# Will this change to a Trainium2 kernel pass its check?

The kernel runs 3 model parts in a row (pythia, gemma, granited) on the 8 cores of one Trainium2 chip. It is written with Tile and Bass and kept as a source tree under src/, which a build step joins into one file. The check builds it, runs it in the instruction-level simulator with the race detector on, and compares the outputs with a reference. The source before the change passes.

## The change

~~~diff
--- a/src/common/plan.py
+++ b/src/common/plan.py
@@ -67,7 +67,7 @@
     },
     "gemma": {
         "xT": (0, 1, 6), "k": (2,), "v": (3,), "rot": (7,), "q": (4, 5), "scores": (6,), "probs": (1,), "mix": (7,),
-        "gain": (2,), "warm": (4, 5, 5, 5), "row": (1,), "y": (2, 3), "mean_y": (0,), "mean_x": (6,), "x1T": (0, 7),
+        "gain": (2,), "warm": (3, 4, 5, 5, 5), "row": (1,), "y": (2, 3), "mean_y": (0,), "mean_x": (6,), "x1T": (0, 7),
         "r2": (6,), "unit": (4, 5, 2, 3), "unit_relay": (2, 3, 4, 5, 0, 1), "down": (6, 7), "mean_z": (0,),
     },
     "granited": {"s": (6,), "kt": (5, 0), "mm": (1, 2, 3), "small": (4,)},
--- a/src/gemma/down.py
+++ b/src/gemma/down.py
@@ -10,7 +10,12 @@
 ORDER = [(r, g, j) for some in (range(6), (6, 7)) for g in range(NG) for r in some for j in range(3)]
 def product(k, t):
     z = k.bank("down", [P, COLS])
-    accumulate(k.nc, z[:], [(k.hid[t, g][:, r, j, :], k.w_down[9 * r + 3 * g + j]) for r, g, j in ORDER])
+    pairs = [(k.hid[t, g][:, r, j, :], k.w_down[9 * r + 3 * g + j]) for r, g, j in ORDER]
+    first = len(ORDER) // 3 if t > 1 else len(ORDER)
+    accumulate(k.nc, z[:], pairs[:first], last=first == len(ORDER))
+    if t > 1:
+        finish(k, t - 2)
+        accumulate(k.nc, z[:], pairs[first:], first=False)
     my_share(k, t, "z", z[:])
     k.last_part = times(k.nc, k.zg[t % 2][:], z[:], k.g_m2[:])
 def finish(k, t):
@@ -32,11 +37,10 @@
     for t in range(NT):
         product(k, t)
         share(k, t, "z")
-        if t:
-            finish(k, t - 1)
-        else:
+        if t == 0:
             k.ex_hid.settle()
         yield
+    finish(k, NT - 2)
 def finish_last(k):
     finish(k, NT - 1)
 
--- a/src/gemma/heads.py
+++ b/src/gemma/heads.py
@@ -1,7 +1,7 @@
 from src.common.base import ACTF, P
 from src.common.exchange import open_block
 from src.common.handover import own_columns
-from src.common.matmul import accumulate, transposed
+from src.common.matmul import accumulate, keep_warm, transposed
 from src.common.order import run
 from src.common.softmax import exp_rows, masked_shift, scale_rows
 from src.gemma.config import CAP, COLS, NT, SCORE
@@ -17,6 +17,8 @@
     for g, engine in enumerate(("dve", "act", "dve")):
         transpose_x(k, 0, (g,), engine)
     input_stats(k, 0)
+def warm_up(k):
+    keep_warm(k, k.consts.ident, 20, P)
 def first_pair(k):
     for g, engine in enumerate(("dve", "act", "dve")):
         transpose_x(k, 1, (g,), engine)
--- a/src/schedule.py
+++ b/src/schedule.py
@@ -4,7 +4,7 @@
 from src.gemma import plan as gemma_plan
 from src.gemma.down import down, finish_last, next_rows, store_tile
 from src.gemma.gate_up import later_groups
-from src.gemma.heads import attention, first_pair, first_tile, k_and_v, open_kv, second_pair
+from src.gemma.heads import attention, first_pair, first_tile, k_and_v, open_kv, second_pair, warm_up
 from src.gemma.middle import first_group, output_projections
 from src.granited import loads as granited_loads
 from src.granited import plan as granited_plan
@@ -39,6 +39,7 @@
     k.loads.advance()
     open_kv(k)
     first_tile(k)
+    warm_up(k)
     run(parts)
     first_pair(k)
     k.loads.advance()
@@ -66,9 +67,9 @@
     run(tiles, 1)
     run(steps)
     k.loads.advance(g.last_part)
-    store_tile(g, 1)
     run(tiles)
     k.loads.advance(g.last_part)
+    store_tile(g, 1)
     take_input(k, next_rows(g))
     k.behind_send[0, "mix"] = [lambda: finish_last(g)]
     k.behind_send[0, "x"], k.behind_send[1, "mix"] = [lambda: store_tile(g, 2)], [lambda: store_tile(g, 3)]
~~~

## Review

The diff moves finish(k, t - 2) inside product, between two accumulate calls of one group on the bank "down", and delays store_tile(g, 1). This read of src/gemma/down.py, the file of the second hunk, asks which tiles finish and store_tile read and write, and which of them alternate on t % 2.

~~~text
$ cat -n src/gemma/down.py | sed -n '1,75p'
1	from src.common.base import F32, P
2	from src.common.exchange import open_block, row_halves
3	from src.common.handover import store
4	from src.common.matmul import accumulate
5	from src.common.vector import add_scaled, times
6	from src.gemma.config import COLS, D, NG, NT
7	from src.gemma.consts import row_gain
8	from src.gemma.oproj import my_share, scale, share
9	from src.gemma.plan import allocate_down
10	ORDER = [(r, g, j) for some in (range(6), (6, 7)) for g in range(NG) for r in some for j in range(3)]
11	def product(k, t):
12	    z = k.bank("down", [P, COLS])
13	    accumulate(k.nc, z[:], [(k.hid[t, g][:, r, j, :], k.w_down[9 * r + 3 * g + j]) for r, g, j in ORDER])
14	    my_share(k, t, "z", z[:])
15	    k.last_part = times(k.nc, k.zg[t % 2][:], z[:], k.g_m2[:])
16	def finish(k, t):
17	    add_scaled(k.nc, k.out_mine[t][:], k.zg[t % 2][:], scale(k, t, "z"), k.x1[:, t, :])
18	    rows = k.out_rows[t]
19	    if t:
20	        k.ex_out.root(rows, k.out_mine[t][:], lambda rank: rows[:, rank, :])
21	    else:
22	        k.ex_out.all_gather(row_halves(lambda rank, part: rows[part, rank, :], k.out_mine[t]), rows, 32)
23	def store_tile(k, t):
24	    store(k, k.nc.sync, slice(P * t, P * t + P), slice(0, D), k.out_rows[t][:].rearrange("p r c -> p (r c)"))
25	def next_rows(k):
26	    return k.out_rows[0][0:32].rearrange("p r c -> p (r c)")[:, 0:2048]
27	def down(k):
28	    allocate_down(k)
29	    k.map.free("xs")
30	    k.g_m2 = row_gain(k, k.map.tile("xs", "g_m2", [P, COLS], F32), 1)
31	    k.ex_out = open_block(k, "gemma_out", [k.rows["z"], *k.out_rows], 2 * NT, 6)
32	    for t in range(NT):
33	        product(k, t)
34	        share(k, t, "z")
35	        if t:
36	            finish(k, t - 1)
37	        else:
38	            k.ex_hid.settle()
39	        yield
40	def finish_last(k):
41	    finish(k, NT - 1)
~~~

The read showed k.zg[t % 2] alternating on two tiles (lines 15 and 17), and k.rows["z"] shared by one exchange block (line 31). With finish moved to t - 2 inside product, share for t + 1 runs before scale for t, as it did before (lines 32 to 36). This grep asks where share, scale, my_share and the rows and mean_z behind them stand.

~~~text
$ grep -rnE 'def (my_share|share|scale|run|accumulate|keep_warm|bank|open_block|root|all_gather|settle|store|take_input)\b|rows\[|\.zg\b|mean_z|"warm"|out_rows|out_mine|behind_send' src
src/pythia/loads.py:10:    return [whole(a, rows[:, 0:SPLIT]), whole(b, rows[:, SPLIT:])]
src/pythia/loads.py:17:    return [whole(tile, rows[:, a:b, :]) for (a, b), tile in zip(UP_STEPS, k.w_up)]
src/pythia/loads.py:29:    full = [whole(t, rows[bass.ds(own + j * P, P), :]) for j, t in enumerate((a, b))]
src/pythia/loads.py:30:    return [*full, Load([rest], [(dst, rows[bass.ds(at, REST), :]) for dst, at in ends])]
src/schedule.py:73:    k.behind_send[0, "mix"] = [lambda: finish_last(g)]
src/schedule.py:74:    k.behind_send[0, "x"], k.behind_send[1, "mix"] = [lambda: store_tile(g, 2)], [lambda: store_tile(g, 3)]
src/gemma/down.py:15:    k.last_part = times(k.nc, k.zg[t % 2][:], z[:], k.g_m2[:])
src/gemma/down.py:17:    add_scaled(k.nc, k.out_mine[t][:], k.zg[t % 2][:], scale(k, t, "z"), k.x1[:, t, :])
src/gemma/down.py:18:    rows = k.out_rows[t]
src/gemma/down.py:20:        k.ex_out.root(rows, k.out_mine[t][:], lambda rank: rows[:, rank, :])
src/gemma/down.py:22:        k.ex_out.all_gather(row_halves(lambda rank, part: rows[part, rank, :], k.out_mine[t]), rows, 32)
src/gemma/down.py:24:    store(k, k.nc.sync, slice(P * t, P * t + P), slice(0, D), k.out_rows[t][:].rearrange("p r c -> p (r c)"))
src/gemma/down.py:26:    return k.out_rows[0][0:32].rearrange("p r c -> p (r c)")[:, 0:2048]
src/gemma/down.py:31:    k.ex_out = open_block(k, "gemma_out", [k.rows["z"], *k.out_rows], 2 * NT, 6)
src/gemma/plan.py:82:    k.out_rows = m.tiles("out", "out_rows", NT, [P, N_CORES, COLS])
src/gemma/plan.py:83:    k.out_mine = m.tiles("mine", "out_mine", NT, [P, COLS])
src/gemma/plan.py:84:    k.zg = m.tiles("mine", "zg", 2, [P, COLS], F32)
src/gemma/plan.py:85:    k.row["z"], k.rows["z"] = m.tile("mine", "row_z", [P, P], F32), m.tile("mine", "rows_z", [P, P], F32)
src/gemma/loads.py:43:        loads.append(whole(w, rows[n]))
src/gemma/oproj.py:7:def my_share(k, t, n, values):
src/gemma/oproj.py:10:def share(k, t, n):
src/gemma/oproj.py:17:    block.everyone(k.rows[n][32 * t : 32 * t + 8, :], row, "R p q -> S (R p) q")
src/gemma/oproj.py:23:def scale(k, t, n):
src/gemma/oproj.py:26:    nc.tensor.matmul(ps[:], k.rows[n][eight, :], k.consts.ones32[eight, 0:1], start=True, stop=True)
src/common/handover.py:3:def store(k, queue, rows, cols, tile):
src/common/handover.py:6:    k.nc.scalar.copy(dst, rows[:, bass.ds(k.rank(k.nc.scalar) * width, width)])
src/common/reduce.py:19:    def share(self, mine, rows, first):
src/common/reduce.py:21:        place = lambda rank, part: rows[part, first + w * rank : first + w * rank + w]
src/common/arena.py:15:    def bank(self, n, shape, dtype=F32, name="ps"):
src/common/arena.py:47:    def bank(self, use, shape, dtype=F32):
src/common/order.py:7:def run(steps, count=None):
src/common/order.py:20:    def run(self, n=None):
src/common/plan.py:64:        "warm": (3,), "ga": (6,), "rot": (2,), "norm": (4, 5, 6, 7), "norm3": (6, 7, 6), "qkv": (0, 1, 2, 3, 4, 5),
src/common/plan.py:70:        "gain": (2,), "warm": (4, 5, 5, 5), "row": (1,), "y": (2, 3), "mean_y": (0,), "mean_x": (6,), "x1T": (0, 7),
src/common/plan.py:71:        "r2": (6,), "unit": (4, 5, 2, 3), "unit_relay": (2, 3, 4, 5, 0, 1), "down": (6, 7), "mean_z": (0,),
src/common/matmul.py:2:def accumulate(nc, out, pairs, first=True, last=True, **how):
src/common/matmul.py:27:        k.nc.tensor.matmul(ps[:, i, :], rows[:, i, :], k.consts.ident[square, square], start=True, stop=True)
src/common/matmul.py:32:def keep_warm(k, zeros, n, cols=512):
src/common/matmul.py:33:    ps = k.bank("warm", [P, cols])
src/common/exchange.py:8:def open_block(k, name, outs, arrivals, lanes, pile=False):
(55 lines in all)
~~~

The grep showed that oproj.py lines 17 and 26 index rows by tile (32 * t on line 17), out_rows and out_mine hold NT tiles, and src/common/arena.py defines bank twice, on line 15 by n and on line 47 by use. This read of src/common/arena.py asks how bank steps through a list such as "warm".

~~~text
$ cat -n src/common/arena.py | sed -n '1,75p'
1	from src.common.base import BF16, BYTES, F32
2	from src.common.plan import ALIGN, BANKS, REGIONS, check
3	BANK_BYTES = 2048
4	def tile_bytes(shape, dtype):
5	    size = BYTES[dtype]
6	    for n in shape[1:]:
7	        size *= n
8	    return (size + ALIGN - 1) // ALIGN * ALIGN
9	def by_slice(steps, tiles):
10	    return [(tile, i) for (a, b), tile in zip(steps, tiles) for i in range(b - a)]
11	class Arena:
12	    def __init__(self, sbuf, psum):
13	        check()
14	        self.sbuf, self.psum, self.made = sbuf, psum, 0
15	    def bank(self, n, shape, dtype=F32, name="ps"):
16	        self.made += 1
17	        return self.psum.tile(list(shape), dtype, name=f"{name}_{self.made}", offset=n * BANK_BYTES)
18	class Map:
19	    def __init__(self, arena, layer):
20	        self.arena, self.regions, self.banks = arena, REGIONS[layer], BANKS.get(layer, {})
21	        self.used, self.turns = dict.fromkeys(self.regions, 0), {}
22	        self.calls = dict.fromkeys(self.banks, 0)
23	    def _reserve(self, region, name, size):
24	        start, room = self.regions[region]
25	        at = self.used[region]
26	        assert at + size <= room, (region, name, at, size, room)
27	        self.used[region] = at + size
28	        return start + at
29	    def tile(self, region, name, shape, dtype=BF16):
30	        at = self._reserve(region, name, tile_bytes(shape, dtype))
31	        return self.arena.sbuf.tile(list(shape), dtype, name=name, offset=at)
32	    def tiles(self, region, name, n, shape, dtype=BF16):
33	        return [self.tile(region, f"{name}{i}", shape, dtype) for i in range(n)]
34	    def turn(self, region, name, shape, dtype=BF16, n=2):
35	        size = tile_bytes(shape, dtype)
36	        if (region, name) not in self.turns:
37	            self.turns[region, name] = [self._reserve(region, name, n * size), size, 0]
38	        at, room, count = ring = self.turns[region, name]
39	        assert size <= room, (region, name, size, room)
40	        ring[2] += 1
41	        return self.arena.sbuf.tile(list(shape), dtype, name=name, offset=at + count % n * room)
42	    def free(self, *regions):
43	        for region in regions:
44	            self.used[region] = 0
45	            for key in [k for k in self.turns if k[0] == region]:
46	                del self.turns[key]
47	    def bank(self, use, shape, dtype=F32):
48	        banks = self.banks[use]
49	        n = banks[self.calls[use] % len(banks)]
50	        self.calls[use] += 1
51	        return self.arena.bank(n, shape, dtype, use)
~~~

The grep placed accumulate at line 2 and keep_warm at line 32 of src/common/matmul.py. This read asks how accumulate sets start and stop when first or last is False, and which bank and operands keep_warm takes.

~~~text
$ cat -n src/common/matmul.py | sed -n '1,45p'
1	from src.common.base import BF16, P
2	def accumulate(nc, out, pairs, first=True, last=True, **how):
3	    pairs = list(pairs)
4	    for n, (stationary, moving) in enumerate(pairs):
5	        ins = nc.tensor.matmul(
6	            out, stationary, moving, start=first and n == 0, stop=last and n == len(pairs) - 1, **how
7	        )
8	    return ins
9	def accumulating(nc, out, pairs, pauses=()):
10	    pairs = list(pairs)
11	    for n, (stationary, moving) in enumerate(pairs):
12	        nc.tensor.matmul(out, stationary, moving, start=n == 0, stop=n == len(pairs) - 1)
13	        if n in pauses:
14	            yield
15	def blockwise(nc, out, stationary, moving, first, last):
16	    return nc.tensor.matmul(out, stationary, moving, start=first, stop=last, skip_group_check=True)
17	def transposes(nc, outs, sources, ident):
18	    for out, source in zip(outs, sources, strict=True):
19	        ins = nc.tensor.transpose(out, source, ident)
20	    return ins
21	def transposed(k, use, shape, sources, ident=None):
22	    ps = k.bank(use, shape, BF16)
23	    transposes(k.nc, [ps[:, i, :] for i in range(shape[1])], sources, k.consts.ident[:] if ident is None else ident)
24	    return ps
25	def rows_to_columns(k, ps, rows, square):
26	    for i in range(rows.shape[1]):
27	        k.nc.tensor.matmul(ps[:, i, :], rows[:, i, :], k.consts.ident[square, square], start=True, stop=True)
28	def row_to_all(k, ps, row):
29	    k.nc.tensor.matmul(ps, k.consts.ones_row[:], row, start=True, stop=True)
30	def copy(nc, engine, out, source):
31	    return nc.vector.tensor_copy(out, source) if engine == "dve" else nc.scalar.copy(out, source)
32	def keep_warm(k, zeros, n, cols=512):
33	    ps = k.bank("warm", [P, cols])
34	    for _ in range(n):
35	        k.nc.tensor.matmul(ps[:], zeros[:, 0:P], zeros[:, 0:cols], start=True, stop=True)
~~~

The reads showed that arena.py line 49 steps through a list by its call count and that keep_warm takes the next "warm" bank; accumulate keeps the group open for last=False. The new call takes bank 3, also the "v" bank of plan.py's diff. This read of src/schedule.py, a hunk's file, asks in which order open_kv, warm_up, down, finish and store_tile are issued.

~~~text
$ cat -n src/schedule.py | sed -n '26,85p'
26	    k.loads.advance()
27	    up_beside_attention(k)
28	    up_rest(k)
29	    return k
30	def pythia_to_gemma(program, p, ins, out):
31	    parts = pythia_down(p)
32	    run(parts, 1)
33	    k = gemma_plan.begin(program, ins, out)
34	    k.loads = gemma_loads.batches(k)
35	    k.loads.advance()
36	    run(parts, 1)
37	    k.x = p.y
38	    gemma_plan.allocate_attention(k)
39	    k.loads.advance()
40	    open_kv(k)
41	    first_tile(k)
42	    run(parts)
43	    first_pair(k)
44	    k.loads.advance()
45	    k_and_v(k)
46	    p.sums.settle()
47	    second_pair(k)
48	    return k
49	def gemma_stages(k):
50	    last = attention(k)
51	    output_projections(k, last)
52	    first_group(k)
53	def gemma_to_granited(program, g, ins, out):
54	    k = granited_plan.begin(program, ins, out)
55	    k.loads, k.keys_relay = granited_loads.batches(k), Relay(k, "keys", ("pe", "dve", "act"))
56	    load_small(k)
57	    later_groups(g)
58	    tiles, steps = down(g), prepare(k)
59	    run(tiles, 1)
60	    k.loads.advance(g.last_part)
61	    run(steps, 1)
62	    run(tiles, 1)
63	    run(steps, 1)
64	    k.loads.advance(g.last_part)
65	    store_tile(g, 0)
66	    run(tiles, 1)
67	    run(steps)
68	    k.loads.advance(g.last_part)
69	    store_tile(g, 1)
70	    run(tiles)
71	    k.loads.advance(g.last_part)
72	    take_input(k, next_rows(g))
73	    k.behind_send[0, "mix"] = [lambda: finish_last(g)]
74	    k.behind_send[0, "x"], k.behind_send[1, "mix"] = [lambda: store_tile(g, 2)], [lambda: store_tile(g, 3)]
75	    behind_attention(k, 0, first_attention(k))
76	    g.ex_out.settle()
77	    return k
78	def schedule(program, ins, outs):
79	    p = pythia_stages(program, ins["pythia"], outs[0])
80	    g = pythia_to_gemma(program, p, ins["gemma"], outs[1])
81	    gemma_stages(g)
82	    r = gemma_to_granited(program, g, ins["granited"], outs[2])
83	    for n in range(1, LAYERS):
84	        layer(r, n)
85	    for block in (r.ex, r.ex_rows):
~~~

Lines 32 to 35 of matmul.py showed that keep_warm takes one bank per call. This read of src/gemma/heads.py, a hunk's file, asks whether the "v" tile is already live when warm_up takes bank 3.

~~~text
$ cat -n src/gemma/heads.py | sed -n '1,75p'
1	from src.common.base import ACTF, P
2	from src.common.exchange import open_block
3	from src.common.handover import own_columns
4	from src.common.matmul import accumulate, transposed
5	from src.common.order import run
6	from src.common.softmax import exp_rows, masked_shift, scale_rows
7	from src.gemma.config import CAP, COLS, NT, SCORE
8	from src.gemma.consts import make_mask, one_plus
9	from src.gemma.qkv import (
10	    input_scale, input_stats, project_k, project_q, project_v, rotary_tables, rotate_k, transpose_x,
11	)
12	def open_kv(k):
13	    k.ex_kv = open_block(k, "gemma_kv", [*k.k_raw, *k.v], 4, 4)
14	def first_tile(k):
15	    k.nc.scalar.preload_act_table_set("exp_and_others")
16	    one_plus(k, k.ga, k.ga_raw[:])
17	    for g, engine in enumerate(("dve", "act", "dve")):
18	        transpose_x(k, 0, (g,), engine)
19	    input_stats(k, 0)
20	def first_pair(k):
21	    for g, engine in enumerate(("dve", "act", "dve")):
22	        transpose_x(k, 1, (g,), engine)
23	    input_stats(k, 1)
24	    input_scale(k, 0)
25	def k_and_v(k):
26	    run(project_k(k, 0))
27	    k.rot0, k.rot1 = rotary_tables(k, 0), rotary_tables(k, 1)
28	    run(k.rot0, 1)
29	    run(project_v(k, 0))
30	def second_pair(k):
31	    for t in (2, 3):
32	        transpose_x(k, t, (0, 1), "dve")
33	        transpose_x(k, t, (2,), "act")
34	        if t == 2:
35	            run(k.rot0)
36	    input_stats(k, 2)
37	    input_stats(k, 3)
38	    for t in range(NT):
39	        own_columns(k, k.xs[:, t, :], k.x[t], COLS)
40	    k.consts.build("ones_row", "ones32", "ident32")
41	    rotate_k(k, 0)
42	    run(project_k(k, 1))
43	    input_scale(k, 1)
44	    run(project_v(k, 1))
45	    run(k.rot1, 1)
46	def attend(k, t):
47	    nc, first = k.nc, max(t - 2, 0)
48	    keys = list(range(first, t + 1))
49	    n = P * len(keys)
50	    s = k.bank("scores", [P, n])
51	    for u in sorted({j // 2 for j in keys}):
52	        mine = [j for j in keys if j // 2 == u]
53	        lo, hi = mine[0], mine[-1] + 1
54	        cols = slice(P * (lo % 2), P * (lo % 2) + P * (hi - lo))
55	        pairs = [(k.qT[t][:, h, :], k.kT[u][:, h, cols]) for h in range(2)]
56	        accumulate(nc, s[:, P * (lo - first) : P * (hi - first)], pairs)
57	    b = k.att[t % 2]
58	    th, p, st = b["th"][:, 0:n], b["p"][:, 0:n], b["st"]
59	    nc.scalar.activation(out=th, in_=s[:], func=ACTF.Tanh, scale=SCORE)
60	    mask = k.mask[:, 3 - len(keys) :, :].rearrange("p a b -> p (a b)")
61	    masked_shift(nc, th, st[:, 0:1], th, mask, CAP)
62	    exp_rows(nc, p, th, st[:, 0:1], negated=True, total=st[:, 1:2])
63	    scale_rows(nc, p, p, st[:, 2:3], st[:, 1:2])
64	    yield
65	    ps = transposed(k, "probs", [P, len(keys), P], [p[:, P * i : P * i + P] for i in range(len(keys))])
66	    pT = b["pT"][:, 0:n].rearrange("p (a b) -> p a b", b=P)
67	    nc.vector.tensor_copy(pT, ps[:])
68	    yield
69	    mix = k.bank("mix", [P, 2, P])
70	    for h in range(2):
71	        accumulate(nc, mix[:, h, :], [(k.v[j // 2][:, h, j % 2, :], pT[:, i, :]) for i, j in enumerate(keys)])
72	    nc.scalar.copy(k.mix[t][:], mix[:])
73	    k.ex_mix.everyone(k.mixT[t][:], k.mix[t][:], "R p h q -> S p R h q")
74	def attention(k):
75	    k.nc.vector.memset(k.zeros[:], 0.0)
~~~

Line 49 of arena.py makes the bank depend on the number of earlier calls for the same use. With the list lengthened from four to five entries, a later wrap would shift. This grep asks for each place in src that calls keep_warm or warm_up or allocates the "down", "mean_z" or "v" banks, and for where settle, root and everyone are defined.

~~~text
$ grep -rnE 'keep_warm|warm_up|"(down|mean_z|v|k|warm|mean_)"|def (root|settle|everyone|all_gather|send|lane)|mean_|NT = ' src
src/pythia/down.py:22:    banks = [k.bank("down", [P, CW]) for _ in range(2)]
src/pythia/down.py:32:    k.down_relay = Relay(k, "down", ("pe", "act"))
src/pythia/config.py:3:NT = T // P
src/pythia/head.py:2:from src.common.matmul import keep_warm
src/pythia/head.py:13:    keep_warm(k, k.mask, n, T - P)
src/pythia/plan.py:12:    k.v = m.tile("att", "v", [P, NT, HC, HD + 1])
src/gemma/down.py:12:    z = k.bank("down", [P, COLS])
src/gemma/config.py:3:NT = 4
src/gemma/consts.py:3:from src.common.matmul import keep_warm, row_to_all
src/gemma/consts.py:20:    keep_warm(k, k.zeros, n, 256)
src/gemma/plan.py:27:    k.v = m.tiles("qkv", "v", 2, [P, 2, 2, P])
src/gemma/qkv.py:36:    ps = k.bank("k", [P, 256])
src/gemma/qkv.py:46:    ps = k.bank("v", [P, 2, P])
src/gemma/gate_up.py:60:def send_hidden(k, g, t, n):
src/gemma/oproj.py:25:    ps = k.bank("mean_" + n, [P, 1])
src/common/reduce.py:6:    def send(self, part):
src/common/reduce.py:36:    def send(self, part):
src/common/plan.py:64:        "warm": (3,), "ga": (6,), "rot": (2,), "norm": (4, 5, 6, 7), "norm3": (6, 7, 6), "qkv": (0, 1, 2, 3, 4, 5),
src/common/plan.py:66:        "up": (4, 5, 0, 1), "down": (0, 1, 2, 3), "sums": (4, 5),
src/common/plan.py:69:        "xT": (0, 1, 6), "k": (2,), "v": (3,), "rot": (7,), "q": (4, 5), "scores": (6,), "probs": (1,), "mix": (7,),
src/common/plan.py:70:        "gain": (2,), "warm": (4, 5, 5, 5), "row": (1,), "y": (2, 3), "mean_y": (0,), "mean_x": (6,), "x1T": (0, 7),
src/common/plan.py:71:        "r2": (6,), "unit": (4, 5, 2, 3), "unit_relay": (2, 3, 4, 5, 0, 1), "down": (6, 7), "mean_z": (0,),
src/common/matmul.py:32:def keep_warm(k, zeros, n, cols=512):
src/common/matmul.py:33:    ps = k.bank("warm", [P, cols])
src/common/exchange.py:37:    def settle_oldest(self):
src/common/exchange.py:44:    def settle(self, keep=0):
src/common/exchange.py:63:    def everyone(self, dst, src, pattern):
src/common/exchange.py:84:    def root(self, dst, src, slot):
src/common/exchange.py:86:        def sends(rank, chip):
src/common/exchange.py:91:        def sends(rank, chip):
src/common/exchange.py:95:    def all_gather(self, halves, landing, packets):
src/granited/norm.py:32:def mean_square(k, parts, spread):
src/granited/mlp.py:7:from src.granited.norm import gram, mean_square, rstd, scaled_input, small
src/granited/mlp.py:22:    gu, ms = gate_up(k, xg, of(k, l, "wgu0", "wgu1", "wgu2", "wgu3"), lambda: mean_square(k, parts, spread))
src/granited/attention.py:8:from src.granited.norm import gram, mean_square, rstd, scaled_input, small
src/granited/attention.py:46:    ps, ms = qkv_matmuls(k, xg, wq, wkv, lambda: mean_square(k, parts, c["ones"][:]))
~~~

Product 2 now runs finish 0, yet store_tile(g, 0) stays at schedule.py line 65, before the third run(tiles, 1) on line 66. Hazards: (a) that copy reads out_rows[0] too early; (b) warm bank 3 meets pythia "down" (0 to 3) or "v"; (c) the longer warm list wraps; (d) finish inside an open group. What does open_block do with out_rows, and how are arrivals ordered?

~~~text
$ cat -n src/common/exchange.py | sed -n '1,80p'
1	import concourse.bass as bass
2	from src.common.base import GROUP, N_CORES
3	from src.common.routes import BY_XOR, TO_ROOT, arms, engines, route
4	RING = 59
5	class Exchange:
6	    def __init__(self, tc):
7	        self.tc, self.blocks = tc, []
8	def open_block(k, name, outs, arrivals, lanes, pile=False):
9	    blocks = k.exchange.blocks
10	    blocks.append(Block(k.exchange.tc, name, outs, arrivals, lanes, pile, first=not blocks))
11	    return blocks[-1]
12	class Block:
13	    def __init__(self, tc, name, outs, arrivals, lanes, pile, first):
14	        self.tc, self.pile = tc, pile
15	        n = RING if first else arrivals + lanes
16	        self.block = tc.collective(replica_groups=GROUP, shared_outs=[o[:] for o in outs], sems=n, stream=name)
17	        self.cc = self.block.__enter__()
18	        slots = list(self.cc.sems)[n - arrivals - lanes :]
19	        self.arrivals, self.lanes = slots[:arrivals], slots[arrivals:]
20	        self.unread = []
21	        self.expected = {}
22	    def arrival(self):
23	        sem = self.arrivals.pop(0)
24	        self.expected[id(sem)] = 0
25	        return sem
26	    def landed(self, sem, acquire):
27	        return self.cc.wait_inc(sem, self.expected.pop(id(sem)), acquire=[a[:] for a in acquire])
28	    def turn(self):
29	        self.lanes.append(self.lanes.pop(0))
30	    def _lane(self):
31	        lane = self.lanes[0]
32	        if not self.pile:
33	            self.turn()
34	            while any(u[0] is lane for u in self.unread):
35	                self.settle_oldest()
36	        return lane
37	    def settle_oldest(self):
38	        lane = self.unread[0][0]
39	        mine = [u for u in self.unread if u[0] is lane]
40	        self.unread = [u for u in self.unread if u[0] is not lane]
41	        count = sum(u[1] for u in mine)
42	        sources = [source for u in mine for source in u[2]]
43	        self.cc.wait_inc(lane, count, acquire_for_writing=sources, block_collective=True)
44	    def settle(self, keep=0):
45	        while len(self.unread) > keep:
46	            self.settle_oldest()
47	    def release(self, tile):
48	        while any(source.tensor.name == tile[:].tensor.name for u in self.unread for source in u[2]):
49	            self.settle_oldest()
50	    def _sent(self, lane, count, sources):
51	        if self.block is not None:
52	            self.block.__exit__(None, None, None)
53	            self.block = None
54	        self.unread.append((lane, count, sources))
55	    def broadcast(self, dst, src, to=None, **pattern):
56	        arrived, lane = to or self.arrivals.pop(0), self._lane()
57	        inc = self.cc.remote_dma_broadcast_einops(dst, src, remote_sem=arrived, local_sem=lane, **pattern)
58	        self._sent(lane, self.tc.nc.gpsimd.remote_dma_broadcast_local_sem_inc, [src])
59	        if to is None:
60	            self.cc.wait_inc(arrived, inc, acquire=[dst])
61	        else:
62	            self.expected[id(to)] += inc
63	    def everyone(self, dst, src, pattern):
64	        self.broadcast(dst, src, repeat=pattern)
65	    def direct(self, sends, landing, packets=None):
66	        arrived, lane = self.arrivals.pop(0), self._lane()
67	        due, sent = [], set()
68	        for rank, chip in arms(self.tc):
69	            due = due or arriving(sends, chip)
70	            mine = [(route(chip[rank], chip[to], mask), chip[to], dst, src) for to, mask, dst, src in sends(rank, chip)]
71	            self.cc.remote_dma_fused([transfer(*one, arrived, packets) for one in mine], local_sem=lane)
72	            sent.add(sum(engines(mask) for mask, *_ in mine))
73	            if len(set(due)) > 1 and due[rank]:
74	                self.cc.wait_inc(arrived, due[rank], acquire=[landing[:]])
75	        (count,) = sent
76	        self._sent(lane, count, [src for *_, src in mine])
77	        if len(set(due)) == 1:
78	            self.cc.wait_inc(arrived, due[0], acquire=[landing[:]])
79	    def to_mate(self, dst, src, landing):
80	        self.direct(lambda rank, chip: [(rank ^ 1, None, dst(rank), src(rank))], landing)
~~~

Lines 16 and 74 to 78 of exchange.py showed that open_block hands out_rows to tc.collective as shared_outs and that direct announces arrivals by a wait_inc that names the landing in acquire; all_gather itself lay past the end. Hazard (a) then turns on Tile: does a read of a shared_outs tile before its acquire get refused, pass as unwritten, or wait?

~~~text
$ grep -rnE 'shared_outs|acquire=|acquire:|[Uu]ninitiali[sz]ed|never written|not been written|before (it is|being) written|without (a )?(writer|write|release)' lib/concourse
(library or docs, not printed)
~~~

The grep showed a setting check_uninitialized_reads in lib/concourse/timeline_sim.py line 176 and, in square_exchange.py and mesh.py, acquire described as what orders consumers; the definition was not among the lines. Hazard (a) now asks whose bytes out_rows[0] holds. This read of src/common/plan.py asks where gemma's "out" region lies and who lay there earlier.

~~~text
$ cat -n src/common/plan.py | sed -n '1,80p'
1	SBUF_BYTES = 212480
2	ALIGN = 32
3	def stack(at, **sizes):
4	    out = {}
5	    for name, size in sizes.items():
6	        assert size % ALIGN == 0, (name, size)
7	        out[name] = (at, size)
8	        at += size
9	    assert at <= SBUF_BYTES, (out, at)
10	    return out
11	REGIONS = {
12	    "shared": stack(210688, shared=1792),
13	    "pythia": {
14	        **stack(0, wup=51200, hmT=20480, head=89600),
15	        **stack(161280, att=28960, hid=10240, mix=3072, early=4480, late=2656),
16	        **stack(0, res=10560, part0=5120),
17	        **stack(16384, y=20480),
18	        **stack(64512, part1=5120, spare=4096),
19	        **stack(94720, dn=66560, recv=20480, sum=7680),
20	    },
21	    "gemma": {
22	        **stack(36864, w_qkv=18432, xT0=9216, xT1=9216, wo=9216, wr=9216, w0=24576, qkv=18432, mixT=16384, q=8192),
23	        **stack(184320, low=5920, att=12384),
24	        **stack(0, hid3=18432, hid0=18432, hid2=18432, hid1=18432),
25	        **stack(116736, h2=18432, w1=24576, w2=24576),
26	        **stack(190240, x1T=4096, mlp=8288, tok=928, first=2176, xs=2304, x1=2656),
27	        **stack(135168, down1=8064),
28	        **stack(159744, out=18432),
29	        **stack(82944, mine=5632),
30	    },
31	    "granited": {
32	        **stack(116736, kv_raw=4096, kv=4096, s0=8192, small=2048),
33	        **stack(143360, s1=8192, s2=8192),
34	        **stack(18432, s3=8192, s4=8192),
35	        **stack(55296, s5=8192, s6=8192),
36	        **stack(36864, s7=8192, s8=8192),
37	        **stack(73728, s9=8192),
38	        **stack(92160, s10=8192, s11=8192, s12=8192),
39	        **stack(135168, s13=8192),
40	        **stack(0, act=6144, xm=2048, gain=2048, recv2=3968, xt=1024),
41	        **stack(178176, recv=6144, const=18304),
42	        **stack(184320, gain_rows=4096),
43	        **stack(82944, rows=4096),
44	    },
45	}
46	LIVE = (
47	    "pythia: wup hmT head att hid mix early late",
48	    "pythia: wup hmT dn att hid mix early late",
49	    "pythia: res part0 y part1 spare dn recv sum hid mix late, gemma: w_qkv wo wr first",
50	    "pythia: res part0 y part1 spare recv sum late, gemma: w_qkv first xT0 wo wr w0 qkv mixT q att xs",
51	    "pythia: y, gemma: w_qkv first xT0 xT1 wo wr w0 qkv mixT q low att xs",
52	    "gemma: wo wr w0 h2 mixT low x1T mlp tok first xs x1 w2",
53	    "gemma: hid3 hid0 hid2 hid1 wo wr w0 h2 w1 w2 low x1T mlp tok first xs x1, shared: shared",
54	    "gemma: hid0 hid1 hid2 hid3 wo w0 down1 out mine tok first xs x1, granited: kv_raw kv s0 small s1 s2 const recv",
55	    "gemma: hid1 hid2 hid3 wo w0 down1 out mine tok first xs x1, granited: kv_raw kv s0 small s1 s2 s3 s4 const recv",
56	    "gemma: hid2 hid3 wo w0 down1 out mine tok first xs x1, granited: kv_raw kv s0 small s1 s2 s3 s4 s5 s6 const recv",
57	    "gemma: hid3 wo w0 down1 out mine tok first xs x1,"
58	    "granited: kv_raw kv s0 small s1 s2 s3 s4 s5 s6 s7 s8 const recv",
59	    "gemma: out mine tok first xs x1, granited: kv_raw kv s0 small s1 s2 s3 s4 s5 s6 s7 s8 s9 s10 s11 s12 s13 const"
60	    " recv act xm gain recv2 xt, shared: shared",
61	)
62	BANKS = {
63	    "pythia": {
64	        "warm": (3,), "ga": (6,), "rot": (2,), "norm": (4, 5, 6, 7), "norm3": (6, 7, 6), "qkv": (0, 1, 2, 3, 4, 5),
65	        "qkt": (0, 1, 5, 6), "scores": (2,), "probs": (3,), "values": (7,), "mix": (6,), "bup": (6,),
66	        "up": (4, 5, 0, 1), "down": (0, 1, 2, 3), "sums": (4, 5),
67	    },
68	    "gemma": {
69	        "xT": (0, 1, 6), "k": (2,), "v": (3,), "rot": (7,), "q": (4, 5), "scores": (6,), "probs": (1,), "mix": (7,),
70	        "gain": (2,), "warm": (4, 5, 5, 5), "row": (1,), "y": (2, 3), "mean_y": (0,), "mean_x": (6,), "x1T": (0, 7),
71	        "r2": (6,), "unit": (4, 5, 2, 3), "unit_relay": (2, 3, 4, 5, 0, 1), "down": (6, 7), "mean_z": (0,),
72	    },
73	    "granited": {"s": (6,), "kt": (5, 0), "mm": (1, 2, 3), "small": (4,)},
74	}
75	def check():
76	    for line in LIVE:
77	        used = []
78	        for part in line.split(","):
79	            layer, names = part.strip().split(":")
80	            used += [(*REGIONS[layer][name], f"{layer} {name}") for name in names.split()]
~~~

Lines 25 and 28 showed w2 at 159744 (116736 + 18432 + 24576) and out at the same 159744: an early read of out_rows[0] meets old w2 bytes or untagged ones. Hazard (b) is next: line 66 gives pythia "down" banks 0 to 3. This read of src/pythia/down.py asks when its bank 3 is filled and read relative to its yields, given warm_up before run(parts).

~~~text
$ cat -n src/pythia/down.py | sed -n '1,75p'
1	from src.common.base import N_CORES, P
2	from src.common.matmul import accumulate
3	from src.common.relay import Relay, bank_pipeline
4	from src.pythia.attention import owns_rest
5	from src.pythia.config import CW, NF, NT
6	from src.pythia.sums import add_and_share, last_residual, open_sums, residuals, store_rows, sum_last
7	def down_matmuls(k, ps, i, c0, w):
8	    nc = k.nc
9	    ts, cs = slice(i * P, (i + 1) * P), slice(c0, c0 + w)
10	    pairs = [(k.mixT[:, j, ts], k.w_o[j][:, cs]) for j in range(2)]
11	    pairs += [(k.hid[f][:, ts], k.w_down[f][:, cs]) for f in range(NF)]
12	    accumulate(nc, ps, pairs[:-1], last=False)
13	    for arm in nc.tensor.switch_core_id(n=128):
14	        if owns_rest(arm.logical % N_CORES, i):
15	            accumulate(nc, ps, [(k.mixR[:, ts], k.w_o[2][:, cs])], first=False, last=False)
16	    return accumulate(nc, ps, pairs[-1:], first=False)
17	def down_group(k, n, g, part):
18	    chunks = [(a, CW) for a in range(0, g.n * CW, CW)]
19	    if g is k.groups[-1]:
20	        a, w = chunks.pop()
21	        chunks += [(a, w // 2), (a + w // 2, w // 2)]
22	    banks = [k.bank("down", [P, CW]) for _ in range(2)]
23	    steps = [
24	        (
25	            lambda ps, a=a, w=w: down_matmuls(k, ps[:, 0:w], g.i, g.c0 + a, w), "act",
26	            lambda ps, a=a, w=w: k.nc.scalar.copy(part[:, a : a + w], ps[:, 0:w]), [part] * (a == chunks[-1][0]),
27	        )
28	        for a, w in chunks
29	    ]
30	    bank_pipeline(k.down_relay, f"down{n}", steps, banks, [*k.w_down, *k.w_o, k.mixT, k.mixR, *k.hid])
31	def down(k):
32	    k.down_relay = Relay(k, "down", ("pe", "act"))
33	    k.rest_block.settle()
34	    open_sums(k)
35	    residuals(k)
36	    last_residual(k)
37	    yield
38	    parts = []
39	    for n, g in enumerate(k.groups):
40	        region = f"part{min(n, NT - 1) % 2}"
41	        if n in (2, 3):
42	            k.sums.release(parts[n - 2])
43	            k.map.free(region)
44	        parts.append(k.map.tile(region, f"parts{n}", [P, g.n * CW]))
45	        down_group(k, n, g, parts[n])
46	        g.sums.send(parts[n])
47	        if n:
48	            add_and_share(k, k.groups[n - 1])
49	        if n > 1:
50	            store_rows(k, n - 2)
51	    yield
52	    sum_last(k)
53	    store_rows(k, NT - 1)
~~~

Lines 37 to 53 of pythia/down.py put the "down" banks before the second yield, so (b) closes against pythia "down"; "v" comes with k_and_v, schedule.py line 45. Line 176 of timeline_sim.py named the setting check_uninitialized_reads, so what does lib/concourse/bass_interp.py, listed beside it, say of unwritten or stale reads and of races?

~~~text
$ grep -rnE '[Uu]ninit|[Ss]tale|[Uu]nwritten|another tensor|poison|[Rr]ace detect|detect_race|shadow' lib/concourse/bass_interp.py
(library or docs, not printed)
~~~

The last lines named poison fills and a race detector in bass_interp.py, but did not show the rule for a read of stale SBUF, so the label of the failure stays likely; the wrong order itself was read. Still open are the later callers of the "warm" list and the opened group around finish. Does the early copy of out_rows[0] fail as a bad read?

## Verdict

1. The change moves finish(t - 2) into product(t), adds a "warm" call, and moves store_tile(g, 1) behind run(tiles).
2. Before: down.py lines 32 to 39 ran finish(0) in pass 1, before its yield. schedule.py lines 59 and 62 ran passes 0 and 1, so store_tile(g, 0) on line 65 followed the all_gather into out_rows[0].
3. Now finish(0) lies in product(2), reached by line 66. The diff leaves store_tile(g, 0) on line 65, so its read of out_rows[0] (store, handover.py line 3) is issued before all_gather and before wait_inc with acquire=[landing] (exchange.py lines 74 to 78).
4. Region out starts at 159744 (plan.py line 28), where w2 starts too (line 25: 116736 + 18432 + 24576). The copy therefore meets unwritten out_rows[0] or old w2 bytes. This weighs most; bad read is likely, with a data race against the later remote writes as the alternative.
5. zg: product(2) runs finish(0) before times rewrites zg[0]; program order is kept. Exchange order stays share 0, share 1, finish 0, share 2.
6. Warm bank 3: pythia "down" is issued before its second yield (down.py line 51), and "v" comes in k_and_v (schedule.py line 45). Lane waits there were not read.
7. Open: how many later calls use the "warm" list, and a scale matmul in bank 0 inside the open group in bank 6 or 7.

Forecast: bad read.

## The check

~~~text
tile_stack_pythia_gemma_granited.py: 50 modules, 2488 lines
E   concourse.bass_interp.WorkerFailure: Worker process crashed during simulation: 1 (exit code 1)
E   Worker 1 raised RuntimeError: Attempt to read data for sbuf tensor out_rows0_10513 (id: 399) accessed memory that's potentially conflicting with
E     - w_gate2_9191 (debug: Some(OpDebugInfo(OpDebugInfoData { op_name: None, tensorizer_id: None, filename: Some("tile_stack_pythia_gemma_granited.py"), lineno: Some(133), bass_funcname: Some("common_arena__Map.tile"), kernel_name: Some("test_tile_stack_pythia_gemma_granited:timed_kernel"), 
E    [len(self.mem_ids) = 565]
E   caused by RuntimeError: in instruction I-10797: OpDebugInfo(OpDebugInfoData { op_name: None, tensorizer_id: None, filename: Some("tile_stack_pythia_gemma_granited.py"), lineno: Some(539), bass_funcname: Some("common_handover__store"), kernel_name: Some("test_tile_stack_pythia_gemma_granited:timed_kernel"), 
1 failed
~~~

## Finding the cause

The answer was yes: worker 1 raised in common_handover__store on out_rows0, where w_gate2's bytes still lay. Since the order of schedule.py decides this, the look is at the changed gemma_to_granited: where do store_tile(g, 0), run(tiles, 1), run(steps) and the advances now stand, and which of them follows finish 0 in the third pass?

~~~text
$ cat -n src/schedule.py | sed -n '53,82p'
53	    first_group(k)
54	def gemma_to_granited(program, g, ins, out):
55	    k = granited_plan.begin(program, ins, out)
56	    k.loads, k.keys_relay = granited_loads.batches(k), Relay(k, "keys", ("pe", "dve", "act"))
57	    load_small(k)
58	    later_groups(g)
59	    tiles, steps = down(g), prepare(k)
60	    run(tiles, 1)
61	    k.loads.advance(g.last_part)
62	    run(steps, 1)
63	    run(tiles, 1)
64	    run(steps, 1)
65	    k.loads.advance(g.last_part)
66	    store_tile(g, 0)
67	    run(tiles, 1)
68	    run(steps)
69	    k.loads.advance(g.last_part)
70	    run(tiles)
71	    k.loads.advance(g.last_part)
72	    store_tile(g, 1)
73	    take_input(k, next_rows(g))
74	    k.behind_send[0, "mix"] = [lambda: finish_last(g)]
75	    k.behind_send[0, "x"], k.behind_send[1, "mix"] = [lambda: store_tile(g, 2)], [lambda: store_tile(g, 3)]
76	    behind_attention(k, 0, first_attention(k))
77	    g.ex_out.settle()
78	    return k
79	def schedule(program, ins, outs):
80	    p = pythia_stages(program, ins["pythia"], outs[0])
81	    g = pythia_to_gemma(program, p, ins["gemma"], outs[1])
82	    gemma_stages(g)
~~~

The failing instruction comes from store in handover.py, of which only lines 3 and 6 were printed. This read of src/common/handover.py asks which engine copies out_rows[t], into which buffer, and on which queue the result leaves, so that moving the call can be weighed.

~~~text
$ cat -n src/common/handover.py | sed -n '1,40p'
1	import concourse.bass as bass
2	from src.common.base import N_CORES
3	def store(k, queue, rows, cols, tile):
4	    queue.dma_start(out=k.out[rows, cols], in_=tile, cond=k.rank(queue) == 0)
5	def own_columns(k, dst, rows, width):
6	    k.nc.scalar.copy(dst, rows[:, bass.ds(k.rank(k.nc.scalar) * width, width)])
7	def share_tokens(block, rows, mine):
8	    block.everyone(rows, mine, "R a c -> S (R a) c")
~~~

How many calls use gemma's "warm" list stayed open before the run, and what prepare's steps do between the passes was not read. This grep over src asks for the callers of the function around consts.py line 20, for prepare, and for each use of last_part.

~~~text
$ grep -rnE 'def prepare|prepare\(|consts import|warm|last_part|def advance|def take_input' src
src/pythia/head.py:2:from src.common.matmul import keep_warm
src/pythia/head.py:4:from src.pythia.consts import attn_gains, early_consts, late_consts, mlp_gains, spread_rotary
src/pythia/head.py:12:def warm(k, n):
src/pythia/head.py:13:    keep_warm(k, k.mask, n, T - P)
src/pythia/head.py:31:    warm(k, 6)
src/pythia/head.py:36:    warm(k, 11)
src/pythia/head.py:55:    warm(k, 4)
src/pythia/consts.py:2:from src.common.consts import hide
src/pythia/second.py:4:from src.pythia.consts import up_bias
src/schedule.py:7:from src.gemma.heads import attention, first_pair, first_tile, k_and_v, open_kv, second_pair, warm_up
src/schedule.py:12:from src.granited.consts import load_small
src/schedule.py:42:    warm_up(k)
src/schedule.py:59:    tiles, steps = down(g), prepare(k)
src/schedule.py:61:    k.loads.advance(g.last_part)
src/schedule.py:65:    k.loads.advance(g.last_part)
src/schedule.py:69:    k.loads.advance(g.last_part)
src/schedule.py:71:    k.loads.advance(g.last_part)
src/gemma/down.py:7:from src.gemma.consts import row_gain
src/gemma/down.py:20:    k.last_part = times(k.nc, k.zg[t % 2][:], z[:], k.g_m2[:])
src/gemma/consts.py:2:from src.common.consts import hide
src/gemma/consts.py:3:from src.common.matmul import keep_warm, row_to_all
src/gemma/consts.py:19:def warm(k, n):
src/gemma/consts.py:20:    keep_warm(k, k.zeros, n, 256)
src/gemma/middle.py:5:from src.gemma.consts import column_gains, row_gain, warm
src/gemma/middle.py:13:    warm(k, 14)
src/gemma/middle.py:26:    warm(k, 10)
src/gemma/middle.py:34:    warm(k, 12)
src/gemma/middle.py:37:    warm(k, 8)
src/gemma/heads.py:4:from src.common.matmul import accumulate, keep_warm, transposed
src/gemma/heads.py:8:from src.gemma.consts import make_mask, one_plus
src/gemma/heads.py:20:def warm_up(k):
src/gemma/heads.py:21:    keep_warm(k, k.consts.ident, 20, P)
src/common/layer.py:2:from src.common.consts import Constants
src/common/stream.py:39:    def advance(self, after=None):
src/common/plan.py:64:        "warm": (3,), "ga": (6,), "rot": (2,), "norm": (4, 5, 6, 7), "norm3": (6, 7, 6), "qkv": (0, 1, 2, 3, 4, 5),
src/common/plan.py:70:        "gain": (2,), "warm": (3, 4, 5, 5, 5), "row": (1,), "y": (2, 3), "mean_y": (0,), "mean_x": (6,), "x1T": (0, 7),
src/common/matmul.py:32:def keep_warm(k, zeros, n, cols=512):
src/common/matmul.py:33:    ps = k.bank("warm", [P, cols])
src/granited/layers.py:6:from src.granited.consts import (
src/granited/layers.py:16:def prepare(k):
(41 lines in all)
~~~

Line 4 of handover.py showed that store is a dma_start under cond rank 0; the scalar copy on line 6 belongs to own_columns. schedule.py line 66 stores tile 0 before the third pass on line 67, which holds finish 0. middle.py calls warm four times, matching the four entries left after bank 3. Does moving that one store let the check pass?

The message names a read of out_rows0 in store, while its bytes were last written through w_gate2. store is a dma_start on the sync queue (handover.py line 4, rank 0 only), which agrees with worker 1 raising. Region out begins at 159744, as w2 does (plan.py lines 25 and 28). The change moved finish(k, 0), whose all_gather fills out_rows[0], from pass 1 of down to product(k, 2). schedule.py lines 60, 63 and 67 run passes 0, 1 and 2, so store_tile(g, 0) on line 66 is issued between passes 1 and 2, before that all_gather and its acquire. The change delayed store_tile(g, 1) but left store_tile(g, 0) in place.

~~~diff
--- a/src/schedule.py
+++ b/src/schedule.py
@@ -63,10 +63,10 @@
     run(tiles, 1)
     run(steps, 1)
     k.loads.advance(g.last_part)
-    store_tile(g, 0)
     run(tiles, 1)
     run(steps)
     k.loads.advance(g.last_part)
+    store_tile(g, 0)
     run(tiles)
     k.loads.advance(g.last_part)
     store_tile(g, 1)
~~~

The store of tile 0 is now issued after finish(k, 0) in pass 2, so the read of out_rows0 likely waits for the arrival and the message goes away. The check likely passes; the scale matmul inside the open down group is the remaining risk.

~~~text
tile_stack_pythia_gemma_granited.py: 50 modules, 2488 lines
Relative error of output 0 in the simulator: 3.905e-03
Relative error of output 1 in the simulator: 6.765e-03
Relative error of output 2 in the simulator: 7.911e-03
1 passed
~~~

The fix was run again with one part left out at a time (lines of the changed kernel):
- src/schedule.py:66: needed; without it: E   concourse.bass_interp.WorkerFailure: Worker process crashed during simulation: 1 (exit code 1)
- src/schedule.py:70: needed; without it: E   AssertionError: relative error 5.230110e-01 > 2e-2 in output 1

## Why

The change moves finish(k, 0), whose all_gather fills out_rows[0], from the second pass of down into product(k, 2), in the third pass. In src/schedule.py store_tile(g, 0) stays between these two passes, so its dma_start on nc.sync is issued ahead of that all_gather. Worker 1 raised in store: its read of out_rows0 was reported as potentially conflicting with w_gate2. With the store moved behind the third pass, the check passed. Putting the early store back beside the late one crashed a worker again, its detail unprinted; leaving out the late store instead gave a relative error of 0.523 in output 1.

In these runs and in the source before the change, tile 0's store held where it was issued only after the pass containing finish(k, 0), and failed where it was issued before that pass.

Read before the verdict: src/gemma/down.py:1-75, src/common/arena.py:1-75, src/common/matmul.py:1-45, src/schedule.py:26-85, src/gemma/heads.py:1-75, src/common/exchange.py:1-80, src/common/plan.py:1-80, src/pythia/down.py:1-75.
